# Will this change to a Trainium2 kernel pass its check?

The kernel runs 3 model parts in a row (swinl, vae, smol135) on the 8 cores of one Trainium2 chip. It is written with Tile and Bass and kept as a source tree under src/, which a build step joins into one file. The check builds it, runs it in the instruction-level simulator with the race detector on, and compares the outputs with a reference. The source before the change passes.

## The change

~~~diff
--- a/src/swinl/back.py
+++ b/src/swinl/back.py
@@ -3,22 +3,22 @@
 from src.swinl import ln2, mlp, oproj, out, plan
 from src.vae import plan as vae_plan
 def run(m, sent):
-    st, s, V = m.st, m.s, m.nc.vector
+    st, s = m.st, m.s
     st.wait("sp", sent)
     plan.chunks(m, ("down", 1), ("up", 2), ("down", 2), ("up", 3), ("down", 3))
     m.loads["c1"] = m.stream.send(vae_plan.conv(m, m.v.wc1, "c1"))
-    for g, batch in ((0, 0), (1, 0), (0, 1), (1, 1)):
-        oproj.heads(m, g, batch)
-    pipes.warm(m, 4, 4)
+    for g in range(2):
+        oproj.heads(m, g, 0)
+    pipes.warm(m, 4, 12)
     there = oproj.heads(m, 2, 0)
     st.wait("pe", m.late)
     late, i = consts.columns(m, 1, 5)
     i = st.pe(i)
-    later = oproj.heads(m, 2, 1)
+    for g in range(3):
+        later = oproj.heads(m, g, 1)
     m.projected = later[1]
-    st.wait("dve", there[1], i)
-    V.tensor_copy(m.c.vec1[:], late)
-    h2t, high = ln2.first(m, there)
+    h2t, high = ln2.first(m, there, late, i)
+    pipes.warm(m, 7, 5)
     low, tiles, gelus = mlp.run(m, h2t, high, later)
     m.nc.scalar.preload_act_table_set("sqrt_and_others")
     m.stat, read = out.stats(m, low)
@@ -33,6 +33,5 @@
     m.sent1 = exchange.over(m)
     plan.landed(m, "dve", plan.SEL)
     consts.rope(m)
-    st.wait("pe", gelus)
-    m.x2r = out.save_rest(m, mlp.rest(m, tiles))
+    m.rest = tiles
 
--- a/src/swinl/ln2.py
+++ b/src/swinl/ln2.py
@@ -2,13 +2,15 @@
 from src.common.api import ALU, BF16, IDENT
 from src.common.consts import column
 from src.swinl import oproj
-def first(m, there):
+def first(m, there, late, turned):
     s, st, V, S, P, n = m.s, m.st, m.nc.vector, m.nc.scalar, m.nc.tensor, 100
     (a, _), (b, _) = oproj.spots(m, 0)
     e = norms.token_stats(m, ((a, there[0]), (b, there[1])), s.st2[:n], s.mv2[:n])
     mean, rs = s.mv2[:n, 0:1], s.rs2[:n, 1:2]
     st.wait("act", e)
     e = st.act(norms.deviation(S, s.rs2[:n, 0:1], s.mv2[:n, 1:2], m.c.eps[:n, 0:1]))
+    st.wait("dve", turned)
+    V.tensor_copy(m.c.vec1[:], late)
     st.wait("dve", e)
     e = st.dve(m.nc.vector.reciprocal(rs, s.rs2[:n, 0:1]))
     st.wait("dve", e)
@@ -16,7 +18,6 @@
     low = st.dve(V.tensor_scalar(out=s.h2[:n, 0:384], in0=a, scalar1=mean, scalar2=rs, op0=ALU.subtract, op1=ALU.mult))
     st.wait("act", shift)
     high = st.act(S.activation(out=s.h2[:n, 384:768], in_=b, func=IDENT, scale=rs, bias=s.nb2[:n, :]))
-    S.preload_act_table_set("gelu_apprx_tanh_and_others")
     out = []
     for half, there in enumerate((low, high)):
         st.wait("pe", there)
@@ -31,6 +32,7 @@
             else:
                 i = S.activation(out=s.h2t[:, 3 + f, :], in_=spot(f), func=IDENT, scale=g, bias=b)
         out.append((st.dve, st.act)[half](i))
+    S.preload_act_table_set("gelu_apprx_tanh_and_others")
     return out, high
 def later(m, there):
     s, st, V, n = m.s, m.st, m.nc.vector, 64
--- a/src/swinl/mlp.py
+++ b/src/swinl/mlp.py
@@ -57,6 +57,7 @@
     return st.pe(i), tiles, done[-1]
 def rest(m, tiles):
     s = m.s
+    m.st.wait("pe", *m.loads["rest"])
     for u in range(HIDDEN):
         i = down(m, u, tiles[4:], s.hid, 4)
         if u == 1:
@@ -64,7 +65,7 @@
     return m.st.pe(i)
 def later_up(m, a, b, *there):
     s, st = m.s, m.st
-    st.wait("pe", m.h2tb, m.x2, m.x2r, *there)
+    st.wait("pe", m.h2tb, m.x2, *there)
     for u in range(a, b):
         i = up(m, u, m.bank[LATER[u // 8]][:, 64 * (u % 8) : 64 * (u % 8) + 64], s.h2tb, start=u % 8 == 0)
     return st.pe(i)
--- a/src/swinl/plan.py
+++ b/src/swinl/plan.py
@@ -23,7 +23,9 @@
 def up(m, c):
     return cut(m.s.wup[c][:], rows(m.ins["swinl_w_up"][:, 768 * c : 768 * c + 768]), 3)
 def down(m, c):
-    return cut(m.s.wdn[c][:], rows(m.ins["swinl_w_down"][768 * c : 768 * c + 768, :]), 3)
+    return cut(m.s.wdn[c][:, :, 0:512], rows(m.ins["swinl_w_down"][768 * c : 768 * c + 768, 0:512]), 2)
+def down_rest(m):
+    return [(m.s.wdn[c][:, :, 512:768], rows(m.ins["swinl_w_down"][768 * c : 768 * c + 768, 512:768])) for c in range(4)]
 def chunks(m, *names):
     for name, n in names:
         m.loads[name, n] = m.stream.send((up if name == "up" else down)(m, n))
--- a/src/vae/first.py
+++ b/src/vae/first.py
@@ -1,14 +1,15 @@
 from src.common import exchange, norms, pipes
-from src.swinl import mlp, out
-from src.vae import fold, gn, plan
+from src.swinl import mlp
+from src.swinl import plan as layer1
+from src.vae import gn, plan
 from src.vae.config import FIRST, N, NORM, TILES, WIDE, XS
 def run(m):
     v, st, V, S, P = m.v, m.st, m.nc.vector, m.nc.scalar, m.nc.tensor
     st.wait("sp", m.projected)
     m.biases = m.stream.send(plan.biases(m))
     st.wait("sp", m.sent1)
-    m.loads["k"] = m.stream.send(plan.attention(m, "k"), depth=4)
     m.loads["c2"] = m.stream.send(plan.conv(m, v.wc2, "c2"), depth=4)
+    m.loads["rest"] = m.stream.send(layer1.down_rest(m), depth=4)
     V.memset(v.s1[:, :, XS : XS + 1], 0.0)
     V.memset(v.s2[:, :, XS - 1 : XS], 0.0)
     spots = pipes.pairs(m, FIRST, XS - 1)
@@ -17,7 +18,7 @@
         P.matmul(spots[o], lhsT=v.ct[0:2, 128 * o : 128 * o + 128], rhs=m.c.ones[0:2, 0 : XS - 1], start=o % 2 == 0, stop=False, skip_group_check=True)
     scale = norms.group_scale(m, NORM, v.st1, (m.got["st1"], 16), "vae_g_r1", "vae_b_r1")
     S.preload_act_table_set("silu_and_others")
-    pipes.warm(m, 5, 12)
+    m.up1 = mlp.later_up(m, 0, 8)
     there = gn.activate(m, v.s1, lambda k: v.xs[:, :, k], WIDE, 2, scale, (m.got["tail"], 2), m.x2)
     done = pipes.conv(m, spots, v.wc1, v.s1, [(e, w) for e, w in zip(there, m.loads["c1"])])
     S.preload_act_table_set("sqrt_and_others")
@@ -30,8 +31,6 @@
         send.to_all(v.st2[:, send.r, :], v.sum2[:], m.got["st2"])
         send.finish()
     m.sent2 = exchange.over(m)
-    m.folded = fold.run(m, (2, 3))
-    m.yo = out.rows(m, 6, m.s.yo, out.tiles(m), m.x2, m.x2r)
-    m.up1 = mlp.later_up(m, 0, 8)
+    m.up2 = mlp.later_up(m, 8, 16)
     return spots
 
--- a/src/vae/fold.py
+++ b/src/vae/fold.py
@@ -1,7 +1,7 @@
 from src.common import pipes
 def run(m, banks):
     v, st = m.v, m.st
-    st.wait("pe", m.h2tb, *m.loads["k"])
+    st.wait("pe", *m.loads["k"])
     for n, bank in enumerate(banks):
         ps, e = pipes.flips(m, bank, [v.wk[:, c, 128 * e : 128 * e + 128] for e in (2 * n, 2 * n + 1) for c in range(4)])
         st.wait("dve", e)
--- a/src/vae/queries.py
+++ b/src/vae/queries.py
@@ -6,7 +6,7 @@
 from src.vae.config import ALL, NORM, SCALE, TILES
 def run(m, h):
     v, st, V, P = m.v, m.st, m.nc.vector, m.nc.tensor
-    st.wait("sp", m.sent4, m.conv2)
+    st.wait("sp", m.conv2, *((m.got[f"h{r}"], 2) for r in range(8)))
     m.stream.send(decode_plan.projections(m) + decode_plan.cache(m, "k", range(1, 6)) + decode_plan.cache(m, "v", range(6)) + decode_plan.out(m) + decode_plan.mlp(m))
     V.memset(v.one[0:1, :], 1.0)
     bias = st.dve(V.tensor_copy(v.bk[:], column(m, "vae_b_k", n=4)))
--- a/src/vae/second.py
+++ b/src/vae/second.py
@@ -1,23 +1,21 @@
 from src.common import exchange, norms, pipes
 from src.common.api import IDENT
-from src.smol135 import keys
 from src.smol135 import plan as decode_plan
-from src.swinl import mlp
-from src.vae import gn, plan
+from src.swinl import mlp, out
+from src.vae import fold, gn, plan
 from src.vae.config import ALL, HALO, N, NORM, SECOND, TAIL, TILES, WIDE, XS
 def run(m, first):
     v, st, V, S, P = m.v, m.st, m.nc.vector, m.nc.scalar, m.nc.tensor
     st.wait("sp", m.sent2)
-    m.loads["q"], m.loads["v"], m.loads["o"] = ([e] for e in m.stream.send(plan.attention(m, "q", "v", "o"), depth=4))
+    m.loads["k"], m.loads["q"], m.loads["v"], m.loads["o"] = ([e] for e in m.stream.send(plan.attention(m, "k", "q", "v", "o"), depth=4))
     m.loads["kn"] = m.stream.send(decode_plan.cache(m, "k", range(1)), depth=4)
     scale = norms.group_scale(m, NORM, v.st2, (m.got["st2"], 16), "vae_g_r2", "vae_b_r2")
     spots = pipes.pairs(m, SECOND, XS - 2)
-    st.wait("pe", *m.biases[2:], m.folded)
+    st.wait("pe", *m.biases[2:], m.h2tb)
     for o in range(TILES):
         P.matmul(spots[o], lhsT=v.b2[0:1, 128 * o : 128 * o + 128], rhs=m.c.ones[0:1, 0 : XS - 2], start=o % 2 == 0, stop=False, skip_group_check=True)
         P.matmul(spots[o], lhsT=m.c.eye, rhs=v.xs[:, HALO:XS, o], start=False, stop=False, skip_group_check=True)
     S.preload_act_table_set("silu_and_others")
-    m.up2 = mlp.later_up(m, 8, 16, m.yo)
     there = gn.activate(m, v.s2, lambda k: first[k], WIDE - 2, 1, scale)
     done = pipes.conv(m, spots, v.wc2, v.s2, [(e, w) for e, w in zip(there, m.loads["c2"])])
     S.preload_act_table_set("sqrt_and_others")
@@ -37,6 +35,9 @@
         send.finish()
     m.sent3 = exchange.over(m)
     m.conv2 = done[-1]
-    m.up3 = mlp.later_up(m, 16, 24)
-    keys.save(m, keys.turn(m, 0, (0, 1), m.loads["kn"][0]))
+    rest = mlp.rest(m, m.rest)
+    m.x2r = out.save_rest(m, rest)
+    fold.run(m, (0, 1))
+    m.yo = out.rows(m, 0, m.s.yo, out.tiles(m), m.x2, m.x2r)
+    m.up3 = mlp.later_up(m, 16, 24, m.x2r)
 
~~~

## Review

The diff moves layer 1's rest of the down projection from back.py, and fold.run and out.rows from first.py, into second.py. Where over src are the banks, m.h2tb, m.yo, m.x2r, m.up1 and m.folded set and used?

~~~text
$ grep -rnE 'm\.(bank|h2tb|yo|x2r|x2|rest|up[123]|folded|sent4|late|projected|conv2)\b|LATER|pipes\.(pairs|flips|warm)|fold\.run' src
src/swinl/ln2.py:23:        spot = lambda f: m.bank[4 + half][:].bitcast(BF16)[:, 128 * f : 128 * f + n]
src/swinl/ln2.py:50:    spot = lambda f: m.bank[2][:].bitcast(BF16)[:, n * f : n * f + n]
src/swinl/mlp.py:6:LATER = (5, 6, 7)
src/swinl/mlp.py:36:    tiles = [m.bank[b][:, 100 * k : 100 * k + 100] for b, n in ((6, 4), (7, 2)) for k in range(n)]
src/swinl/mlp.py:43:        ps = m.bank[RING[u % 4]][:, 0:100]
src/swinl/mlp.py:47:            m.h2tb = ln2.turn(m, h2b, x1b[1])
src/swinl/mlp.py:67:    st.wait("pe", m.h2tb, m.x2, m.x2r, *there)
src/swinl/mlp.py:69:        i = up(m, u, m.bank[LATER[u // 8]][:, 64 * (u % 8) : 64 * (u % 8) + 64], s.h2tb, start=u % 8 == 0)
src/swinl/mlp.py:76:        out.append(gelu(m, u, m.bank[LATER[u // 8]][:, 64 * (u % 8) : 64 * (u % 8) + 64], m.s.hidb))
src/swinl/mlp.py:80:    spots = [m.bank[LATER[0]][:, 64 * f : 64 * f + 64] for f in range(6)]
src/swinl/front.py:41:    m.late = m.latesem, 16 * len(late)
src/swinl/attn.py:6:    return m.bank[u % 4][:, 0:320]
src/swinl/attn.py:40:    ps = m.bank[4 + j][:].bitcast(BF16)
src/swinl/attn.py:45:            ps, col = m.bank[7][:].bitcast(BF16), col - 512
src/swinl/attn.py:55:    out, ps = s.pt[:, p % 4, j, first : first + n], m.bank[7 if dve else 4 + j][:].bitcast(BF16)[:, 0:n]
src/swinl/attn.py:69:                out = m.bank[bank][32 * i : 32 * i + 32, :]
src/swinl/attn.py:75:    m.nc.scalar.activation(out=m.s.ln[:], in_=m.bank[7][:, 0:320], func=LN).then_inc(l.act, 1)
src/swinl/attn.py:85:    V.tensor_tensor(out=s.mix[g][:], in0=m.bank[6][:, 0:320], in1=s.rec[:, g % 2, :], op=ALU.mult).then_inc(l.dve, 1)
src/swinl/back.py:12:    pipes.warm(m, 4, 4)
src/swinl/back.py:14:    st.wait("pe", m.late)
src/swinl/back.py:18:    m.projected = later[1]
src/swinl/back.py:25:    m.x2 = out.save(m, read)
src/swinl/back.py:29:        st.wait("pool", m.x2)
src/swinl/back.py:37:    m.x2r = out.save_rest(m, mlp.rest(m, tiles))
src/swinl/qkv.py:12:    bank = m.bank[PROJECT_BANK[name if name[0] == "V" else name[0]]]
src/swinl/qkv.py:25:    bank = m.bank[PROJECT_BANK[name.upper() if name[0] == "v" else name[0].upper()]]
src/swinl/out.py:8:        i = V.bn_stats(out=s.st1[:, 6 * k : 6 * k + 6], in_=m.bank[6][:, 100 * k + HALO : 100 * k + HALO + BLOCK])
src/swinl/out.py:13:    return m.st.act(m.nc.scalar.activation(out=m.v.xs[:, 0:100, :].rearrange("p t k -> p k t"), in_=m.bank[6][:, 0:400].rearrange("p (k t) -> p k t", k=4), func=COPY))
src/swinl/out.py:16:    return m.st.act(m.nc.scalar.activation(out=m.s.xr[:].rearrange("p k t -> p (k t)"), in_=m.bank[7][:, 0:200], func=COPY))
src/swinl/out.py:19:    ps = m.bank[bank][:n, 0:384].bitcast(BF16)
src/swinl/ln1.py:38:            ps = m.bank[f][:, 0:160].bitcast(BF16)
src/swinl/ln1.py:48:        ps, g, b = m.bank[f][:, 0:160].bitcast(BF16), s.gb[:, 0, f : f + 1], s.gb[:, 1, f : f + 1]
src/swinl/oproj.py:4:    return [(m.bank[2 * batch + c][: TOKENS[batch], 0:384], slice(384 * c, 384 * c + 384)) for c in range(2)]
src/vae/first.py:7:    st.wait("sp", m.projected)
src/vae/first.py:14:    spots = pipes.pairs(m, FIRST, XS - 1)
src/vae/first.py:20:    pipes.warm(m, 5, 12)
src/vae/first.py:21:    there = gn.activate(m, v.s1, lambda k: v.xs[:, :, k], WIDE, 2, scale, (m.got["tail"], 2), m.x2)
src/vae/first.py:33:    m.folded = fold.run(m, (2, 3))
src/vae/first.py:34:    m.yo = out.rows(m, 6, m.s.yo, out.tiles(m), m.x2, m.x2r)
src/vae/first.py:35:    m.up1 = mlp.later_up(m, 0, 8)
(93 lines in all)
~~~

The grep gave bank 6 and 7 for layer 1's output tiles and banks 5, 6, 7 for the later up products; it was cut at 40 lines of 93, so the list is incomplete. From the mlp.py hits: which banks, tiles and waits do run, rest, later_up and what follows use?

~~~text
$ cat -n src/swinl/mlp.py | sed -n '1,80p'
1	from src.common.api import ALU, GELU
2	from src.common.consts import column
3	from src.swinl import ln2, oproj, plan
4	from src.swinl.config import HIDDEN
5	RING = (4, 5, 0, 1)
6	LATER = (5, 6, 7)
7	def split(m, batch, x1, *there):
8	    s, st, V, out = m.s, m.st, m.nc.vector, []
9	    for (ps, cols), e in zip(oproj.spots(m, batch), there):
10	        n = ps.shape[0]
11	        st.wait("dve", e)
12	        st.wait("dve", st.dve(V.tensor_copy(x1[:n, 0, cols], ps)))
13	        out.append(st.dve(V.tensor_tensor(out=x1[:n, 1, cols], in0=ps, in1=x1[:n, 0, cols], op=ALU.subtract)))
14	    return out
15	def up(m, u, ps, src, start=True):
16	    for k in range(6):
17	        i = m.nc.tensor.matmul(ps, lhsT=m.s.wup[u // 6][:, k, 128 * (u % 6) : 128 * (u % 6) + 128], rhs=src[:, k, :], start=start and k == 0, stop=k == 5, skip_group_check=True)
18	    return i
19	def down(m, u, spots, hid, first):
20	    for k, out in enumerate(spots):
21	        f = first + k
22	        i = m.nc.tensor.matmul(out, lhsT=m.s.wdn[u // 6][:, u % 6, 128 * f : 128 * f + 128], rhs=hid[:, u, :], start=u == 0 and k == 0, stop=u == HIDDEN - 1, skip_group_check=True)
23	    return i
24	def residual(m, spots, x1, first):
25	    P, n = m.nc.tensor, spots[0].shape[1]
26	    plan.landed(m, "pe", plan.BD)
27	    for k, out in enumerate(spots):
28	        cols = slice(128 * (first + k), 128 * (first + k) + 128)
29	        for part in range(2):
30	            P.matmul(out, lhsT=x1[:n, part, cols], rhs=m.c.eye[:n, :n], start=False, stop=False, skip_group_check=True)
31	        P.matmul(out, lhsT=m.s.bd[0:1, cols], rhs=m.c.ones[0:1, 0:n], start=False, stop=False, skip_group_check=True)
32	def gelu(m, u, ps, hid):
33	    return m.st.act(m.nc.scalar.activation(out=hid[:, u, :], in_=ps, func=GELU, bias=column(m, "swinl_b_up", u)))
34	def run(m, h2t, high, later):
35	    s, st = m.s, m.st
36	    tiles = [m.bank[b][:, 100 * k : 100 * k + 100] for b, n in ((6, 4), (7, 2)) for k in range(n)]
37	    x1 = split(m, 0, s.x1, high, high)
38	    h2b = ln2.later(m, later)
39	    x1b = split(m, 1, s.x1b, h2b, h2b)
40	    done = []
41	    for u in range(HIDDEN):
42	        st.wait("pe", *(h2t if u == 0 else x1[u - 2 : u - 1] if u in (2, 3) else done[u - 4 : u - 3] if u >= 4 else ()), *m.loads["up", u // 6])
43	        ps = m.bank[RING[u % 4]][:, 0:100]
44	        st.wait("act", st.pe(up(m, u, ps, s.h2t)))
45	        done.append(gelu(m, u, ps, s.hid))
46	        if u == 18:
47	            m.h2tb = ln2.turn(m, h2b, x1b[1])
48	        if u >= 2:
49	            st.wait("pe", done[u - 2], *m.loads["down", (u - 2) // 6])
50	            down(m, u - 2, tiles[:4], s.hid, 0)
51	            if u == 8:
52	                st.wait("pe", *x1)
53	                residual(m, tiles[:4], s.x1, 0)
54	    for u in (HIDDEN - 2, HIDDEN - 1):
55	        st.wait("pe", done[u])
56	        i = down(m, u, tiles[:4], s.hid, 0)
57	    return st.pe(i), tiles, done[-1]
58	def rest(m, tiles):
59	    s = m.s
60	    for u in range(HIDDEN):
61	        i = down(m, u, tiles[4:], s.hid, 4)
62	        if u == 1:
63	            residual(m, tiles[4:], s.x1, 4)
64	    return m.st.pe(i)
65	def later_up(m, a, b, *there):
66	    s, st = m.s, m.st
67	    st.wait("pe", m.h2tb, m.x2, m.x2r, *there)
68	    for u in range(a, b):
69	        i = up(m, u, m.bank[LATER[u // 8]][:, 64 * (u % 8) : 64 * (u % 8) + 64], s.h2tb, start=u % 8 == 0)
70	    return st.pe(i)
71	def later_gelu(m, banks):
72	    m.nc.scalar.preload_act_table_set("gelu_apprx_tanh_and_others")
73	    out = []
74	    for u in range(HIDDEN):
75	        m.st.wait("act", banks[u // 8])
76	        out.append(gelu(m, u, m.bank[LATER[u // 8]][:, 64 * (u % 8) : 64 * (u % 8) + 64], m.s.hidb))
77	    return out
78	def later_down(m, hidden, a, b):
79	    s, st = m.s, m.st
80	    spots = [m.bank[LATER[0]][:, 64 * f : 64 * f + 64] for f in range(6)]
~~~

save_rest and rows lie in src/swinl/out.py; the diff moves their calls to second.py. Which bank, tiles and transposes does out.rows use, and what does each wait cover there?

~~~text
$ cat -n src/swinl/out.py | sed -n '1,60p'
1	from src.common.api import BF16, COPY
2	from src.common.cores import BLOCK, HALO
3	from src.vae import gn
4	def stats(m, there):
5	    s, st, V = m.s, m.st, m.nc.vector
6	    st.wait("dve", there)
7	    for k in range(4):
8	        i = V.bn_stats(out=s.st1[:, 6 * k : 6 * k + 6], in_=m.bank[6][:, 100 * k + HALO : 100 * k + HALO + BLOCK])
9	    read = st.dve(i)
10	    return gn.moments(m, s.st1[:], BLOCK, s.m2[:], s.sum[:], read), read
11	def save(m, there):
12	    m.st.wait("act", there)
13	    return m.st.act(m.nc.scalar.activation(out=m.v.xs[:, 0:100, :].rearrange("p t k -> p k t"), in_=m.bank[6][:, 0:400].rearrange("p (k t) -> p k t", k=4), func=COPY))
14	def save_rest(m, there):
15	    m.st.wait("act", there)
16	    return m.st.act(m.nc.scalar.activation(out=m.s.xr[:].rearrange("p k t -> p (k t)"), in_=m.bank[7][:, 0:200], func=COPY))
17	def rows(m, bank, out, tiles, *there, on="dve"):
18	    st, n = m.st, tiles[0].shape[1]
19	    ps = m.bank[bank][:n, 0:384].bitcast(BF16)
20	    st.wait("pe", *there)
21	    for f, tile in enumerate(tiles):
22	        i = m.nc.tensor.transpose(out=ps[:, 128 * f : 128 * f + 128], in_=tile, identity=m.c.eye)
23	    st.wait(on, st.pe(i))
24	    if on == "act":
25	        return st.act(m.nc.scalar.activation(out=out[:n, :], in_=ps, func=COPY))
26	    return st.dve(m.nc.vector.tensor_copy(out[:n, :], ps))
27	def tiles(m):
28	    own = slice(HALO, HALO + BLOCK)
29	    return [m.v.xs[:, own, f] for f in range(4)] + [m.s.xr[:, f, own] for f in range(2)]
~~~

The hunks of back.py, first.py and fold.py show calls of warm, pairs and flips. Which bank does each helper write, in which order, and what does it wait for before overwriting a bank?

~~~text
$ cat -n src/common/pipes.py | sed -n '1,70p'
1	from src.common.api import BF16
2	def dense(m, spots, w, *sources):
3	    st, out = m.st, []
4	    for o in range(4):
5	        at = 0
6	        for src in sources:
7	            n = src.shape[2]
8	            for k in range(4):
9	                i = m.nc.tensor.matmul(spots[o][:, at : at + n], lhsT=w[:, k, 128 * o : 128 * o + 128], rhs=src[:, k, :], start=k == 0, stop=k == 3)
10	            at += n
11	        out.append(st.pe(i))
12	    return out
13	def pairs(m, banks, n):
14	    return [m.bank[banks[o // 2]][:, 256 * (o % 2) : 256 * (o % 2) + n] for o in range(4)]
15	def conv(m, spots, w, src, there):
16	    st, P, n, out = m.st, m.nc.tensor, spots[0].shape[1], []
17	    for k in range(4):
18	        st.wait("pe", *there[k])
19	        for o in range(4):
20	            for j in range(3):
21	                i = P.matmul(spots[o], lhsT=w[:, k, j, 128 * o : 128 * o + 128], rhs=src[:, k, j : j + n], start=False, stop=k == 3 and j == 2, skip_group_check=True)
22	            if k == 3 and o % 2:
23	                out.append(st.pe(i))
24	    return out
25	def flips(m, bank, blocks):
26	    ps = m.bank[bank][: blocks[0].shape[1]].bitcast(BF16)
27	    for n, block in enumerate(blocks):
28	        i = m.nc.tensor.transpose(out=ps[:, 128 * n : 128 * n + 128], in_=block, identity=m.c.eye)
29	    return ps[:, 0 : 128 * len(blocks)], m.st.pe(i)
30	def warm(m, bank, n, start=True):
31	    for _ in range(n):
32	        m.nc.tensor.matmul(m.bank[bank][:, 256:512], lhsT=m.c.eye, rhs=m.c.tab16[:], start=start, stop=True, skip_group_check=True)
~~~

mlp.rest accumulates in bank 7, columns 0 to 199; out.rows transposes into whichever bank is passed, waiting only on the events passed; flips and warm wait for nothing. The second.py hunk passes banks (0, 1) to fold.run and then 0 to out.rows: which engine reads the fold banks, and does PE wait for it?

~~~text
$ cat -n src/vae/fold.py | sed -n '1,20p'
1	from src.common import pipes
2	def run(m, banks):
3	    v, st = m.v, m.st
4	    st.wait("pe", m.h2tb, *m.loads["k"])
5	    for n, bank in enumerate(banks):
6	        ps, e = pipes.flips(m, bank, [v.wk[:, c, 128 * e : 128 * e + 128] for e in (2 * n, 2 * n + 1) for c in range(4)])
7	        st.wait("dve", e)
8	        e = st.dve(m.nc.vector.tensor_copy(v.wkt[:, 2 * n : 2 * n + 2, :].rearrange("p e c -> p (e c)"), ps))
9	    return e
~~~

The second.py hunk places rest, fold and rows after exchange.over: what stands around them, and which banks and events does the stage use before?

~~~text
$ cat -n src/vae/second.py | sed -n '1,50p'
1	from src.common import exchange, norms, pipes
2	from src.common.api import IDENT
3	from src.smol135 import keys
4	from src.smol135 import plan as decode_plan
5	from src.swinl import mlp
6	from src.vae import gn, plan
7	from src.vae.config import ALL, HALO, N, NORM, SECOND, TAIL, TILES, WIDE, XS
8	def run(m, first):
9	    v, st, V, S, P = m.v, m.st, m.nc.vector, m.nc.scalar, m.nc.tensor
10	    st.wait("sp", m.sent2)
11	    m.loads["q"], m.loads["v"], m.loads["o"] = ([e] for e in m.stream.send(plan.attention(m, "q", "v", "o"), depth=4))
12	    m.loads["kn"] = m.stream.send(decode_plan.cache(m, "k", range(1)), depth=4)
13	    scale = norms.group_scale(m, NORM, v.st2, (m.got["st2"], 16), "vae_g_r2", "vae_b_r2")
14	    spots = pipes.pairs(m, SECOND, XS - 2)
15	    st.wait("pe", *m.biases[2:], m.folded)
16	    for o in range(TILES):
17	        P.matmul(spots[o], lhsT=v.b2[0:1, 128 * o : 128 * o + 128], rhs=m.c.ones[0:1, 0 : XS - 2], start=o % 2 == 0, stop=False, skip_group_check=True)
18	        P.matmul(spots[o], lhsT=m.c.eye, rhs=v.xs[:, HALO:XS, o], start=False, stop=False, skip_group_check=True)
19	    S.preload_act_table_set("silu_and_others")
20	    m.up2 = mlp.later_up(m, 8, 16, m.yo)
21	    there = gn.activate(m, v.s2, lambda k: first[k], WIDE - 2, 1, scale)
22	    done = pipes.conv(m, spots, v.wc2, v.s2, [(e, w) for e, w in zip(there, m.loads["c2"])])
23	    S.preload_act_table_set("sqrt_and_others")
24	    for k in range(TILES):
25	        st.wait("dve", done[k // 2])
26	        i = V.bn_stats(out=v.st3l[:, 6 * k : 6 * k + 6], in_=spots[k][:, 0:N])
27	        if k % 2:
28	            e = st.dve(i)
29	            st.wait("act", e)
30	            for j in (k - 1, k):
31	                S.activation(out=v.xin[:, j, 0:N], in_=spots[j][:, 0:N], func=IDENT)
32	                m.xin = st.act(S.activation(out=v.xin[:, j, N:ALL], in_=spots[j][:, WIDE : WIDE + TAIL], func=IDENT))
33	    e = gn.moments(m, v.st3l[:], N, v.m2[:], v.sum3[:], e)
34	    st.wait("pool", e)
35	    for send in exchange.sends(m):
36	        send.to_all(v.st3[:, send.r, :], v.sum3[:], m.got["st3"])
37	        send.finish()
38	    m.sent3 = exchange.over(m)
39	    m.conv2 = done[-1]
40	    m.up3 = mlp.later_up(m, 16, 24)
41	    keys.save(m, keys.turn(m, 0, (0, 1), m.loads["kn"][0]))
~~~

The earlier grep was cut after line 35 of src/vae/first.py. Where is the wait and event helper defined, which banks do FIRST and SECOND name, and where are the wdn and yo tiles placed or used?

~~~text
$ grep -rnE 'def (wait|pe|dve|act|pool)\b|^(FIRST|SECOND)|"(wdn|wk|wk2|xr|yo|hid|hidb|x1|bd|wq|wv|wo|wc2|kn|wf|h2tb)"|(wk|xr|yo|wdn)\b *=|\.(yo|folded|sent4|rest|bd)\b' src
src/swinl/mlp.py:31:        P.matmul(out, lhsT=m.s.bd[0:1, cols], rhs=m.c.ones[0:1, 0:n], start=False, stop=False, skip_group_check=True)
src/swinl/plan.py:21:    out = [(s.bo[0:1, :], line("b_o"))] + cut(s.wo[:], rows(i["swinl_w_o"]), 2) + [(s.bd[0:1, :], line("b_down"))]
src/swinl/back.py:37:    m.x2r = out.save_rest(m, mlp.rest(m, tiles))
src/vae/first.py:33:    m.folded = fold.run(m, (2, 3))
src/vae/first.py:34:    m.yo = out.rows(m, 6, m.s.yo, out.tiles(m), m.x2, m.x2r)
src/vae/queries.py:9:    st.wait("sp", m.sent4, m.conv2)
src/vae/config.py:5:FIRST, SECOND, NORM = (0, 1), (2, 3), 4
src/vae/rows.py:10:    return st.act(m.nc.scalar.activation(out=v.yo[:N, :], in_=ps, func=COPY))
src/vae/normed.py:22:    m.sent4 = exchange.over(m)
src/vae/second.py:12:    m.loads["kn"] = m.stream.send(decode_plan.cache(m, "k", range(1)), depth=4)
src/vae/second.py:15:    st.wait("pe", *m.biases[2:], m.folded)
src/vae/second.py:20:    m.up2 = mlp.later_up(m, 8, 16, m.yo)
src/vae/second.py:41:    keys.save(m, keys.turn(m, 0, (0, 1), m.loads["kn"][0]))
src/schedule.py:41:    exchange.collect(m, m.y0, [(lambda r: m.y0[96 * cores.BLOCKS[r] : 96 * cores.BLOCKS[r] + 96, :], s.yo[:96, :]), (lambda r: m.y0[768 + 64 * r : 832 + 64 * r, :], s.yob[:64, :])])
src/schedule.py:42:    store(m, 0, m.y0, [(slice(0, 96), s.yo[:96, :]), (slice(768, 832), s.yob[:64, :])], [slice(96, 768), slice(832, 1280)])
src/schedule.py:45:    exchange.collect(m, m.y1, [(lambda r: m.y1[96 * cores.BLOCKS[r] : 96 * cores.BLOCKS[r] + 96, :], v.yo[:96, :])])
src/schedule.py:46:    store(m, 1, m.y1, [(slice(0, 96), v.yo[:96, :])], [slice(96, 768)])
src/schedule.py:50:    m.nc.sync.dma_start(out=m.outs[2][:, :], in_=d.yo[:16, 0:576])
src/common/arena.py:94:    for n, k in (("bias", 3), ("mix", 3), ("ma", 3), ("wup", 4), ("wdn", 4)):
src/common/order.py:21:    def pe(self, instruction):
src/common/order.py:23:    def act(self, instruction):
src/common/order.py:25:    def dve(self, instruction):
src/common/order.py:27:    def pool(self, instruction):
src/common/order.py:29:    def wait(self, name, *events):
src/smol135/mlp.py:44:    return st.dve(V.tensor_copy(d.yo[:N, :], ps))
~~~

fold.py line 8 reads each fold bank on DVE; its event was m.folded, awaited at second.py line 15 before. FIRST is (0, 1), SECOND (2, 3). New rows in bank 0 awaits just m.x2 and m.x2r. Does the order helper, or anything it calls, add a wait for that DVE read?

~~~text
$ cat -n src/common/order.py | sed -n '1,60p'
1	from collections import namedtuple
2	Lanes = namedtuple("Lanes", "pe act dve pool")
3	def lanes(m, name):
4	    return Lanes(*(m.tc.alloc_semaphore(f"{name}_{e}") for e in Lanes._fields))
5	def whole(tensors):
6	    return [t[:] for t in tensors]
7	class Steps:
8	    def __init__(self, m, l):
9	        nc = m.nc
10	        self.lanes = l
11	        self.engines = dict(pe=nc.tensor, act=nc.scalar, dve=nc.vector, pool=nc.gpsimd, sp=nc.sync)
12	        self.count = dict.fromkeys(Lanes._fields, 0)
13	        self.known = {e: {} for e in self.engines}
14	        self.told = {}
15	    def step(self, name, instruction):
16	        sem = getattr(self.lanes, name)
17	        instruction.then_inc(sem, 1)
18	        self.count[name] += 1
19	        self.told[id(sem), self.count[name]] = dict(self.known[name])
20	        return sem, self.count[name]
21	    def pe(self, instruction):
22	        return self.step("pe", instruction)
23	    def act(self, instruction):
24	        return self.step("act", instruction)
25	    def dve(self, instruction):
26	        return self.step("dve", instruction)
27	    def pool(self, instruction):
28	        return self.step("pool", instruction)
29	    def wait(self, name, *events):
30	        known = self.known[name]
31	        for sem, n in events:
32	            if known.get(id(sem), 0) < n:
33	                self.engines[name].wait_ge(sem, n)
34	                known[id(sem)] = n
35	                for k, v in self.told.get((id(sem), n), {}).items():
36	                    known[k] = max(known.get(k, 0), v)
37	    def skip(self, **counts):
38	        for name, n in counts.items():
39	            self.count[name] += n
40	    def last(self, name):
41	        return getattr(self.lanes, name), self.count[name]
~~~

The grep pointed to src/common/arena.py line 94 for the wup and wdn tiles. Which tiles of the VAE and of the decode share their bytes with wdn, hid, x1, bd or wk?

~~~text
$ cat -n src/common/arena.py | sed -n '1,80p'
1	from src.common.api import BF16, F32, U8
2	SBUF_BYTES = 207 * 1024
3	B, F = BF16, F32
4	CONST = [
5	    ("c_tab32", F, 384), ("c_tab16", B, 256), ("c_ones", B, 128), ("c_ones32", F, 128), ("c_eps", F, 3),
6	    ("c_rows0", B, 128), ("c_vec0", F, 6), ("c_rows1", B, 128), ("c_vec1", F, 88), ("c_edge", F, 2), ("c_sel", F, 8), ("c_newmask", F, 36),
7	    ("v_xs", B, 118, 4), ("v_st1", F, 8, 8), ("v_st2", F, 8, 8), ("v_st3", F, 8, 8), ("d_rt", F, 2, 2, 2),
8	]
9	ATT = [
10	    ("s_x", B, 3, 768), ("s_h", B, 3, 768), ("s_ht", B, 6, 320), ("s_wq", B, 6, 384), ("s_wk", B, 6, 384), ("s_wv", B, 6, 384),
11	    ("s_bias0", B, 4, 576), ("s_bias1", B, 4, 576), ("s_bias2", B, 4, 576), ("s_bv", B, 384),
12	    ("s_qt", B, 3, 320), ("s_qz", B, 3, 4, 320), ("s_kt", B, 3, 320), ("s_v", B, 3, 384), ("s_p", B, 15, 384), ("s_mx", F, 32),
13	    ("s_pt", B, 4, 2, 1024), ("s_ln", F, 320), ("s_rec", F, 2, 320), ("s_st", F, 3, 2, 6), ("s_mv", F, 3, 2), ("s_rs", F, 6), ("s_gb16", B, 2, 6), ("s_gb", F, 2, 6),
14	]
15	CONVS = [("v_wc1", B, 4, 3, 512), ("v_wc2", B, 4, 3, 512)]
16	CONVS_NEXT = [("d_w3", B, 5, 960), ("d_wo", B, 9, 576), ("d_wg", B, 5, 192), ("d_wu", B, 5, 192)]
17	ATT_NEXT = [
18	    ("v_wk", B, 4, 512), ("v_wkt", B, 4, 512), ("v_wq", B, 4, 512), ("v_wv", B, 4, 512), ("v_wo", B, 4, 512),
19	    ("d_kn", B, 6, 11, 128), ("d_vn", B, 6, 11, 128), ("v_ht", B, 8, 4, 96), ("v_xin", F, 4, 112),
20	]
21	BACK_FIRST = [("s_wo", B, 6, 768)]
22	BACK_NEXT = [
23	    ("v_s1", B, 4, 119), ("v_s2", B, 4, 118), ("v_ct", B, 512), ("v_b2", B, 512), ("v_st2l", F, 24), ("v_st3l", F, 24), ("v_m2", F, 4, 2), ("v_sum2", F, 8), ("v_sum3", F, 8),
24	    ("v_mom", F, 8), ("v_d", F, 4), ("v_sd", F, 4), ("v_ng", F, 4), ("v_sc", F, 4), ("v_sh", F, 4), ("v_h", B, 4, 96), ("v_h8", B, 4, 16), ("v_qt", B, 4, 112), ("v_q2", B, 4, 112),
25	    ("v_row", B, 112), ("v_bk", B, 4), ("v_one", B, 384),
26	]
27	BACK = [
28	    ("s_mix0", B, 320), ("s_mix1", B, 320), ("s_mix2", B, 320), ("s_ma0", B, 2, 100), ("s_ma1", B, 2, 100), ("s_ma2", B, 2, 100), ("s_mb", B, 3, 2, 64),
29	    ("s_xo", B, 768), ("s_xob", B, 768), ("s_bo", B, 768), ("s_bd", B, 768), ("s_h2", B, 768), ("s_h2b", B, 768), ("s_h2t", B, 6, 100), ("s_h2tb", B, 6, 64),
30	    ("s_x1", B, 2, 768), ("s_x1b", B, 2, 768), ("s_hid", B, 24, 100), ("s_hidb", B, 24, 64), ("s_st2", F, 2, 6), ("s_mv2", F, 2), ("s_rs2", F, 2), ("s_nb2", F, 1),
31	    ("s_st2b", F, 2, 6), ("s_mv2b", F, 2), ("s_rs2b", F, 1), ("s_xr", B, 2, 100), ("s_yb", B, 6, 64), ("s_yo", B, 768), ("s_yob", B, 768), ("s_st1", F, 24), ("s_m2", F, 4, 2), ("s_sum", F, 8), ("s_nil", F, 8),
32	]
33	UP = [(f"s_wup{c}", B, 6, 768) for c in range(4)]
34	UP_NEXT = [
35	    ("v_hn", B, 8, 512), ("v_p", B, 768), ("v_mx", F, 4), ("v_rec", F, 112), ("v_pt", B, 8, 112), ("v_ph", B, 4, 112), ("v_mix", B, 4, 112), ("v_yt", B, 4, 112), ("v_yo", B, 512),
36	    ("d_wd", B, 2, 576), ("d_raw", B, 896), ("d_swap", B, 896), ("d_vnew", B, 3, 2, 64), ("d_sc", F, 12, 36), ("d_e", B, 12, 36), ("d_qa", F, 3, 18), ("d_qr", B, 2, 9, 2), ("d_kr", B, 3, 2),
37	    ("d_nx", F, 18), ("d_mx", F, 18), ("d_m18", F, 1), ("d_dg", F, 18), ("d_mb", F, 18), ("d_es", F, 18), ("d_rec", F, 18), ("d_rs2", F, 18, 2), ("d_un", F, 18, 2), ("d_mix", B, 2, 9),
38	    ("d_x", F, 5, 2), ("d_sq", B, 80), ("d_r", F, 32), ("d_t", F, 80), ("d_h", B, 80), ("d_x1", F, 5, 2), ("d_x1all", F, 8, 10),
39	    ("d_hid", B, 32), ("d_gs", F, 32), ("d_part", F, 80), ("d_parts", F, 8, 80), ("d_tot", F, 80), ("d_y2", B, 80), ("d_yo", B, 640),
40	]
41	DOWN = [(f"s_wdn{c}", B, 6, 768) for c in range(4)]
42	STRETCHES = (((CONST,),), ((ATT,), (((CONVS,), (CONVS_NEXT,)), ATT_NEXT)), ((BACK_FIRST,), (BACK_NEXT,)), ((BACK,),), ((UP,), (UP_NEXT,)), ((DOWN,),))
43	class Owner:
44	    def __init__(self, used):
45	        self._used, self._named = used, {}
46	    def name(self, name, value, *tensors):
47	        self._named[name] = value, tensors
48	    def __getattr__(self, name):
49	        value, tensors = self._named[name]
50	        for t in tensors:
51	            self._used[t.name] = t
52	        return value
53	class Banks(list):
54	    def __init__(self, banks, used):
55	        super().__init__(banks)
56	        self._used = used
57	    def __getitem__(self, n):
58	        bank = super().__getitem__(n)
59	        self._used[bank.name] = bank
60	        return bank
61	def size(entry):
62	    n = 4 if entry[1] == F32 else 2
63	    for d in entry[2:]:
64	        n *= d
65	    return -(-n // 32) * 32
66	def draw(m, stack):
67	    nc = m.nc
68	    stack.enter_context(nc.sbuf_tensor("arena", [128, SBUF_BYTES], U8))
69	    base = nc.sbuf_base - SBUF_BYTES
70	    m.used, m.placed = {}, {}
71	    for owner in "csvd":
72	        setattr(m, owner, Owner(m.used))
73	    def lay(entries, at):
74	        for e in entries:
75	            t = nc.alloc_sbuf_tensor_at(e[0], [128, *e[2:]], e[1], offset=base + at)
76	            getattr(m, e[0][0]).name(e[0][2:], t, t)
77	            m.placed[t.name] = t
78	            at += size(e)
79	        return at
80	    def stretch(uses, at):
~~~

The second.py lines show keys.save and keys.turn on banks 0 and 1 at line 41, a call the diff removes. Who else turns the kn keys, and who uses the load of kn, wkt, the later up events and later_down?

~~~text
$ grep -rnE 'keys\.|"kn"|wkt|later_(gelu|down)|up[123]\b|\.kt\b|fold\b|def (turn|save)' src
src/swinl/ln2.py:47:def turn(m, h, free):
src/swinl/mlp.py:71:def later_gelu(m, banks):
src/swinl/mlp.py:78:def later_down(m, hidden, a, b):
src/swinl/attn.py:22:        i = P.matmul(out, lhsT=s.qz[:, g, h % 4, 128 * t : 128 * t + n], rhs=s.kt[:, g, :], start=False, stop=True)
src/swinl/qkv.py:31:        q.activation(out=s.kt[:, n, :], in_=bank[:, 0:320], func=IDENT, bias=column(m, "swinl_b_k", n)).then_inc(l.act, 1)
src/swinl/out.py:11:def save(m, there):
src/swinl/out.py:14:def save_rest(m, there):
src/vae/first.py:3:from src.vae import fold, gn, plan
src/vae/first.py:33:    m.folded = fold.run(m, (2, 3))
src/vae/first.py:35:    m.up1 = mlp.later_up(m, 0, 8)
src/vae/queries.py:13:    hidden = mlp.later_gelu(m, (m.up1, m.up2, m.up3))
src/vae/queries.py:20:    there = pipes.dense(m, spots, v.wkt, v.qt)
src/vae/fold.py:8:        e = st.dve(m.nc.vector.tensor_copy(v.wkt[:, 2 * n : 2 * n + 2, :].rearrange("p e c -> p (e c)"), ps))
src/vae/attend.py:15:    st.wait("act", mlp.later_down(m, hidden, 0, HIDDEN))
src/vae/second.py:12:    m.loads["kn"] = m.stream.send(decode_plan.cache(m, "k", range(1)), depth=4)
src/vae/second.py:20:    m.up2 = mlp.later_up(m, 8, 16, m.yo)
src/vae/second.py:40:    m.up3 = mlp.later_up(m, 16, 24)
src/vae/second.py:41:    keys.save(m, keys.turn(m, 0, (0, 1), m.loads["kn"][0]))
src/common/arena.py:18:    ("v_wk", B, 4, 512), ("v_wkt", B, 4, 512), ("v_wq", B, 4, 512), ("v_wv", B, 4, 512), ("v_wo", B, 4, 512),
src/smol135/attn.py:4:    def turn(j, banks, *there):
src/smol135/attn.py:5:        turned[j] = keys.turn(m, j, banks, *there)
src/smol135/attn.py:6:    def save(j, *on):
src/smol135/attn.py:7:        saved.append((j, keys.save(m, turned[j], on)))
src/smol135/scores.py:15:            i = P.matmul(m.bank[cached][:, at : at + COLS], lhsT=d.kt[:, j, t, :], rhs=q(j), start=True, stop=True)
src/smol135/prep.py:3:    st.wait("pool", m.up3, m.conv2)
src/smol135/keys.py:3:def turn(m, j, banks, *there):
src/smol135/keys.py:5:    return [(m.d.kt[:, j, a:b, :].rearrange("p t k -> p (t k)"), *pipes.flips(m, bank, [m.d.kn[:, j, t, :] for t in range(a, b)])) for a, b, bank in ((0, 8, banks[0]), (8, 11, banks[1]))]
src/smol135/keys.py:6:def save(m, turned, on=("dve", "act")):
~~~

Order.py adds no wait beyond those passed, and BACK and DOWN stand as own stretches in arena.py, apart from the VAE weights. The grep showed one keys.turn for j = 0, in second.py, removed by the diff, and others behind smol135/attn.py line 4. Does that file turn the keys of j = 0?

~~~text
$ cat -n src/smol135/attn.py | sed -n '1,45p'
1	from src.smol135 import keys, mix, project, rms, rope, scores
2	def run(m):
3	    d, turned, saved = m.d, {}, []
4	    def turn(j, banks, *there):
5	        turned[j] = keys.turn(m, j, banks, *there)
6	    def save(j, *on):
7	        saved.append((j, keys.save(m, turned[j], on)))
8	        return saved[-1][1]
9	    turn(1, (2, 3))
10	    turn(2, (6, 7))
11	    low = save(1, "act")
12	    e = project.tokens(m)
13	    as4 = lambda t: t.rearrange("p (r f b) -> p r f b", r=1, b=2)
14	    e = rms.run(m, 0, d.x[:].unsqueeze(1), "smol135_g_a", as4(d.h[:, 0:10]), e, fill=lambda: low.extend(save(1, "dve")))
15	    m.nc.scalar.preload_act_table_set("exp_and_others")
16	    turn(3, (4, 5))
17	    high = save(2, "dve", "act")
18	    raw, swap, vnew = project.project(m, 1, e)
19	    both = save(3, "dve", "act")
20	    turn(4, (2, 3), *low)
21	    turn(5, (6, 7), *high)
22	    e = rope.run(m, (4, 5), raw, swap, *both)
23	    low, high = save(4, "dve", "act"), save(5, "dve", "act")
24	    e = scores.scores(m, 0, 1, e, turned={4: low, 5: high})
25	    halves = scores.softmax(m, 0, (5, 4), e)
26	    e = mix.mix(m, 3, 4, halves, vnew)
27	    return mix.out(m, 5, e)
~~~

The arena lines name the d tiles but no d_kt in the range printed, and the grep showed m.up1 to m.up3 awaited in queries.py. Which waits does queries.py make ahead of its loads and of its uses of wkt and the PSUM banks, now that m.sent4 is dropped?

~~~text
$ cat -n src/vae/queries.py | sed -n '1,40p'
1	from src.common import pipes
2	from src.common.api import ALU
3	from src.common.consts import column
4	from src.smol135 import plan as decode_plan
5	from src.swinl import mlp
6	from src.vae.config import ALL, NORM, SCALE, TILES
7	def run(m, h):
8	    v, st, V, P = m.v, m.st, m.nc.vector, m.nc.tensor
9	    st.wait("sp", m.sent4, m.conv2)
10	    m.stream.send(decode_plan.projections(m) + decode_plan.cache(m, "k", range(1, 6)) + decode_plan.cache(m, "v", range(6)) + decode_plan.out(m) + decode_plan.mlp(m))
11	    V.memset(v.one[0:1, :], 1.0)
12	    bias = st.dve(V.tensor_copy(v.bk[:], column(m, "vae_b_k", n=4)))
13	    hidden = mlp.later_gelu(m, (m.up1, m.up2, m.up3))
14	    spots = [m.bank[o][:, 0:ALL] for o in range(TILES)]
15	    st.wait("pe", *h, m.xin, *m.loads["q"])
16	    for o, e in enumerate(pipes.dense(m, spots, v.wq, v.h, v.h8)):
17	        st.wait("dve", e)
18	        q = st.dve(V.tensor_scalar(out=v.qt[:, o, :], in0=spots[o], scalar1=column(m, "vae_b_q", o), scalar2=None, op0=ALU.add))
19	    st.wait("pe", q, bias)
20	    there = pipes.dense(m, spots, v.wkt, v.qt)
21	    row = m.bank[NORM][0:1, 0:ALL]
22	    for e in range(TILES):
23	        i = P.matmul(row, lhsT=v.bk[:, e : e + 1], rhs=v.qt[:, e, :], start=e == 0, stop=e == TILES - 1)
24	    there.append(st.pe(i))
25	    for o, e in enumerate(there):
26	        st.wait("dve", e)
27	        out, ps = (v.q2[:, o, :], spots[o]) if o < TILES else (v.row[0:1, :], row)
28	        q2 = st.dve(V.tensor_scalar(out=out, in0=ps, scalar1=SCALE, scalar2=None, op0=ALU.mult))
29	    return q2, hidden
~~~

The attn.py lines turn keys 1 to 5, not 0, and queries.py lines 19-20 put the wkt reads behind a DVE event. The place of kt was not shown: open. Does the check report the unordered accesses to bank 0?

## Verdict

1. The change moves fold.run and out.rows from first.py to second.py, on banks (0, 1) and 0 instead of (2, 3) and 6. 2. fold.py lines 6-8: PE transposes wk into bank 0, then DVE copies that bank into v.wkt; the same follows for bank 1. Before out.rows, PE does not wait for either copy. 3. Before, out.rows wrote bank 6, away from the fold banks, and second.py line 15 waited for m.folded before PE wrote SECOND = (2, 3). 4. Now out.rows follows at once in bank 0. Its PE wait (out.py line 20) covers m.x2 and m.x2r, both ACT events (out.py lines 13 and 16), and m.x2r was issued before the fold. order.py lines 29-36 add no other wait. PE can therefore transpose into bank 0 while DVE reads it: a data race, the heaviest risk. 5. Banks 0 and 1 against first[k]: conv waits for the activations of every k (pipes.py line 18), likely closing the earlier reads. 6. Bank 7: m.up3 now waits for m.x2r, which reads columns 0-199, so this is closed. 7. wdn, hid, x1 and bd lie in the BACK and DOWN stretches, apart from the VAE weights (arena.py line 42). 8. Open: keys.turn for j = 0 is removed and attn.py lines 9-21 turn 1 to 5, so a bad read of kt is likely later, after the race. The dropped m.sent4 wait and the order of the new loads also stay open.

Forecast: data race.

## The check

~~~text
tile_stack_swinl_vae_smol135.py: 44 modules, 1630 lines
E   concourse.bass_interp.WorkerRaceCondition: Worker process crashed during simulation: 1 (exit code 1), 2 (exit code 1), 3 (exit code 1), 4 (exit code 1), 5 (exit code 1), 6 (exit code 1), 7 (exit code 1), 8 (exit code 1)
E   Worker 1 raised bass_rust.PsumBankConflict: PSUM bank conflict (core 0): DVE READ(bank0) and the earlier PE WRITE(bank0) both use PSUM bank 0, partitions 0-31, and nothing orders them: the earlier instruction is PE instruction #972 and engine DVE is only synchronized with PE instructions through #961. Two engines may not access one 2048-byte PSUM bank within the same 32-partition quadrant at the same time, reads included and whether or not their bytes overlap (here partitions 0-95 on PE and 0-127 on DVE): the bank is one single-ported RAM per partition and the hardware does not arbitrate. On trn2 the NEFF runs to completion and NRT reports TRAINIUM_NC_ERROR_TYPE_PSUM_COLLISION (NRT_EXEC_COMPLETED_WITH_ERR, code 1004), a colliding read can return corrupted data and a colliding Activation or DVE write is mostly dropped; measured for every pairing of a PE write, an Activation read or write and a DVE read or write in one block, clean across quadrants and across banks. Order the two with a semaphore wait, or put them on different banks. (neuron-cc's scheduler fences such pairs, in a p
E   Prior Instruction I-6270 :  PE Matmult out=[dt.bfloat16@bank0_set+256:[[1024, 96], [1, 128]]] in=[dt.bfloat16@timed_kernel/c_tab16_95_set:[[256, 128], [1, 128]], dt.bfloat16@timed_kernel/v_xs_106_set+10:[[472, 128], [4, 96]]] start_tensor_calc=True stop_tensor_calc=True is_transpose=True tile_size=(128, 128) tile_position=(0, 0)  layer=timed_kernel
E   Current Instruction I-6256 : DVE TensorCopy wait:S[a_pe]>=104 out=[dt.bfloat16@timed_kernel/v_wkt_142_set:[[2048, 128], [1, 1024]]] in=[dt.bfloat16@bank0_set:[[1024, 128], [1, 1024]]]  update:S[a_dve]++1 layer=timed_kernel
E   Prior WRITE AP: PhysicalAccessPattern(ap=[[1024, 96], [1, 128]], offset=256, dtype=dt.bfloat16, dynamic_ap_info=None, memref='bank0', memsetref='bank0_set', shape_register=None, bass_ap=None)
E   Current READ AP: PhysicalAccessPattern(ap=[[1024, 128], [1, 1024]], offset=0, dtype=dt.bfloat16, dynamic_ap_info=None, memref='bank0', memsetref='bank0_set', shape_register=None, bass_ap=None)
E   Prior Instruction Traceback:
E     File "test_sim_stack_swinl_vae_smol135.py", line 1161, in test_tile_stack_swinl_vae_smol135
E       _rtest()
E     File "test_sim_stack_swinl_vae_smol135.py", line 867, in test_tile_stack_swinl_vae_smol135
E       _ret = tile_stack_swinl_vae_smol135_kernel(tc, ins, outs)
E     File "src/main.py:21, in tile_stack_swinl_vae_smol135_kernel
E       schedule__run(tc, ins, outs)
E     File "src/schedule.py:26, in schedule__run
E       schedule__layers(m)
E     File "src/schedule.py:40, in schedule__layers
E       schedule__section(m, 0, "layers", schedule__through_vae)
E     File "src/schedule.py:31, in schedule__section
E       stages(m)
E     File "src/schedule.py:53, in schedule__through_vae
E       vae_second__run(m, vae_first__run(m))
E     File "src/vae/second.py:41, in vae_second__run
E       m.yo = swinl_out__rows(m, 0, m.s.yo, swinl_out__tiles(m), m.x2, m.x2r)
E     File "src/swinl/out.py:22, in swinl_out__rows
E       i = m.nc.tensor.transpose(out=ps[:, 128 * f : 128 * f + 128], in_=tile, identity=m.c.eye)
E   Current Instruction Traceback:
E     File "test_sim_stack_swinl_vae_smol135.py", line 1161, in test_tile_stack_swinl_vae_smol135
E       _rtest()
E     File "test_sim_stack_swinl_vae_smol135.py", line 867, in test_tile_stack_swinl_vae_smol135
E       _ret = tile_stack_swinl_vae_smol135_kernel(tc, ins, outs)
E     File "src/main.py:21, in tile_stack_swinl_vae_smol135_kernel
E       schedule__run(tc, ins, outs)
E     File "src/schedule.py:26, in schedule__run
E       schedule__layers(m)
E     File "src/schedule.py:40, in schedule__layers
E       schedule__section(m, 0, "layers", schedule__through_vae)
E     File "src/schedule.py:31, in schedule__section
E       stages(m)
E     File "src/schedule.py:53, in schedule__through_vae
E       vae_second__run(m, vae_first__run(m))
...
E       vae_fold__run(m, (0, 1))
E     File "src/vae/fold.py:8, in vae_fold__run
E       e = st.dve(m.nc.vector.tensor_copy(v.wkt[:, 2 * n : 2 * n + 2, :].rearrange("p e c -> p (e c)"), ps))
E   (The other workers' errors are in this exception's `raised`, and on stderr.)
1 failed
~~~

## Finding the cause

The check did report it: DVE's read of bank 0 at fold.py line 8 conflicts with PE's transpose from out.py line 22, called at second.py line 41. In the changed second.py, what stands around that call, and is keys.turn still there?

~~~text
$ cat -n src/vae/second.py | sed -n '1,50p'
1	from src.common import exchange, norms, pipes
2	from src.common.api import IDENT
3	from src.smol135 import plan as decode_plan
4	from src.swinl import mlp, out
5	from src.vae import fold, gn, plan
6	from src.vae.config import ALL, HALO, N, NORM, SECOND, TAIL, TILES, WIDE, XS
7	def run(m, first):
8	    v, st, V, S, P = m.v, m.st, m.nc.vector, m.nc.scalar, m.nc.tensor
9	    st.wait("sp", m.sent2)
10	    m.loads["k"], m.loads["q"], m.loads["v"], m.loads["o"] = ([e] for e in m.stream.send(plan.attention(m, "k", "q", "v", "o"), depth=4))
11	    m.loads["kn"] = m.stream.send(decode_plan.cache(m, "k", range(1)), depth=4)
12	    scale = norms.group_scale(m, NORM, v.st2, (m.got["st2"], 16), "vae_g_r2", "vae_b_r2")
13	    spots = pipes.pairs(m, SECOND, XS - 2)
14	    st.wait("pe", *m.biases[2:], m.h2tb)
15	    for o in range(TILES):
16	        P.matmul(spots[o], lhsT=v.b2[0:1, 128 * o : 128 * o + 128], rhs=m.c.ones[0:1, 0 : XS - 2], start=o % 2 == 0, stop=False, skip_group_check=True)
17	        P.matmul(spots[o], lhsT=m.c.eye, rhs=v.xs[:, HALO:XS, o], start=False, stop=False, skip_group_check=True)
18	    S.preload_act_table_set("silu_and_others")
19	    there = gn.activate(m, v.s2, lambda k: first[k], WIDE - 2, 1, scale)
20	    done = pipes.conv(m, spots, v.wc2, v.s2, [(e, w) for e, w in zip(there, m.loads["c2"])])
21	    S.preload_act_table_set("sqrt_and_others")
22	    for k in range(TILES):
23	        st.wait("dve", done[k // 2])
24	        i = V.bn_stats(out=v.st3l[:, 6 * k : 6 * k + 6], in_=spots[k][:, 0:N])
25	        if k % 2:
26	            e = st.dve(i)
27	            st.wait("act", e)
28	            for j in (k - 1, k):
29	                S.activation(out=v.xin[:, j, 0:N], in_=spots[j][:, 0:N], func=IDENT)
30	                m.xin = st.act(S.activation(out=v.xin[:, j, N:ALL], in_=spots[j][:, WIDE : WIDE + TAIL], func=IDENT))
31	    e = gn.moments(m, v.st3l[:], N, v.m2[:], v.sum3[:], e)
32	    st.wait("pool", e)
33	    for send in exchange.sends(m):
34	        send.to_all(v.st3[:, send.r, :], v.sum3[:], m.got["st3"])
35	        send.finish()
36	    m.sent3 = exchange.over(m)
37	    m.conv2 = done[-1]
38	    rest = mlp.rest(m, m.rest)
39	    m.x2r = out.save_rest(m, rest)
40	    fold.run(m, (0, 1))
41	    m.yo = out.rows(m, 0, m.s.yo, out.tiles(m), m.x2, m.x2r)
42	    m.up3 = mlp.later_up(m, 16, 24, m.x2r)
~~~

The hunk dropped the keys call of second.py. Over src, where are keys turned or saved, and where is kt or the kn load read, in the changed tree?

~~~text
$ grep -rnE 'keys\.|"kn"|d\.kt|d_kt|turned|m\.yo\b|m\.sent4|m\.folded|m\.rest\b' src
src/swinl/ln2.py:5:def first(m, there, late, turned):
src/swinl/ln2.py:12:    st.wait("dve", turned)
src/swinl/back.py:36:    m.rest = tiles
src/vae/normed.py:22:    m.sent4 = exchange.over(m)
src/vae/attend.py:19:    scores, turned, best = [m.bank[b][:ALL, 0:384] for b in SCORES], [], []
src/vae/attend.py:27:        turned += [rows_of_h(m, n) for n in (2 * c, 2 * c + 1)]
src/vae/attend.py:36:        e, out, ps = turned[n]
src/vae/attend.py:52:        e, out, ps = turned[n]
src/vae/second.py:11:    m.loads["kn"] = m.stream.send(decode_plan.cache(m, "k", range(1)), depth=4)
src/vae/second.py:38:    rest = mlp.rest(m, m.rest)
src/vae/second.py:41:    m.yo = out.rows(m, 0, m.s.yo, out.tiles(m), m.x2, m.x2r)
src/common/softmax.py:9:    turned, out = m.bank[banks[0]][0:n, 0:128], m.bank[banks[1]][:, 0:n]
src/common/softmax.py:10:    e = st.pe(P.transpose(out=turned, in_=mx, identity=eye))
src/common/softmax.py:12:    e = st.dve(V.tensor_reduce(out=col[:n, :], in_=turned, axis=X, op=ALU.max))
src/smol135/attn.py:3:    d, turned, saved = m.d, {}, []
src/smol135/attn.py:5:        turned[j] = keys.turn(m, j, banks, *there)
src/smol135/attn.py:7:        saved.append((j, keys.save(m, turned[j], on)))
src/smol135/attn.py:24:    e = scores.scores(m, 0, 1, e, turned={4: low, 5: high})
src/smol135/rope.py:5:    turned = []
src/smol135/rope.py:11:        turned.append(st.pe(i))
src/smol135/rope.py:14:    st.wait("act", turned[0])
src/smol135/rope.py:15:    st.wait("dve", turned[1])
src/smol135/scores.py:4:def scores(m, cached, new, *there, turned):
src/smol135/scores.py:12:        st.wait("pe", *turned.get(j, ()))
src/smol135/scores.py:15:            i = P.matmul(m.bank[cached][:, at : at + COLS], lhsT=d.kt[:, j, t, :], rhs=q(j), start=True, stop=True)
src/smol135/keys.py:5:    return [(m.d.kt[:, j, a:b, :].rearrange("p t k -> p (t k)"), *pipes.flips(m, bank, [m.d.kn[:, j, t, :] for t in range(a, b)])) for a, b, bank in ((0, 8, banks[0]), (8, 11, banks[1]))]
src/smol135/keys.py:6:def save(m, turned, on=("dve", "act")):
src/smol135/keys.py:8:    for (out, ps, there), engine in zip(turned, ("dve", "act")):
~~~

The trace ran the stages from schedule.py line 53. Which stages follow second.py, and in which order?

~~~text
$ cat -n src/schedule.py | sed -n '22,80p'
22	        consts.place(m)
23	        nc = m.nc
24	        m.y0, m.y1 = nc.dram_tensor("y0_all", [1280, 768], BF16), nc.dram_tensor("y1_all", [768, 512], BF16)
25	        with tc.manual_schedule(engines={mybir.EngineType.Pool, mybir.EngineType.SP}):
26	            layers(m)
27	def section(m, n, name, stages):
28	    m.st, done = order.Steps(m, m.lanes[n]), {}
29	    m.used.clear()
30	    with m.tc.tile_critical(name=name, done=done):
31	        stages(m)
32	        for lane in order.Lanes._fields:
33	            if m.st.count[lane]:
34	                done[m.st.last(lane)] = order.whole(m.used.values())
35	        if n == 0:
36	            for event, views in m.stream.finished().items():
37	                done.setdefault(event, []).extend(views)
38	def layers(m):
39	    s, v, d = m.s, m.v, m.d
40	    section(m, 0, "layers", through_vae)
41	    exchange.collect(m, m.y0, [(lambda r: m.y0[96 * cores.BLOCKS[r] : 96 * cores.BLOCKS[r] + 96, :], s.yo[:96, :]), (lambda r: m.y0[768 + 64 * r : 832 + 64 * r, :], s.yob[:64, :])])
42	    store(m, 0, m.y0, [(slice(0, 96), s.yo[:96, :]), (slice(768, 832), s.yob[:64, :])], [slice(96, 768), slice(832, 1280)])
43	    section(m, 1, "decode_attn", decode_attn.run)
44	    exchange.gather(m, d.x1all, d.x1[:].rearrange("p f b -> p (f b)"), "R p f -> S p R f")
45	    exchange.collect(m, m.y1, [(lambda r: m.y1[96 * cores.BLOCKS[r] : 96 * cores.BLOCKS[r] + 96, :], v.yo[:96, :])])
46	    store(m, 1, m.y1, [(slice(0, 96), v.yo[:96, :])], [slice(96, 768)])
47	    section(m, 2, "decode_mlp", decode_mlp.share)
48	    exchange.reduce_to_first(m, d.parts, d.part)
49	    section(m, 3, "decode_total", decode_mlp.total)
50	    m.nc.sync.dma_start(out=m.outs[2][:, :], in_=d.yo[:16, 0:576])
51	def through_vae(m):
52	    swinl_back.run(m, swinl_front.run(m))
53	    second.run(m, first.run(m))
54	    h = normed.run(m)
55	    decode_prep.run(m)
56	    q2, hidden = queries.run(m, h)
57	    yt = attend.run(m, q2, hidden)
58	    vae_rows.run(m, 0, yt)
59	def store(m, n, there, own, others):
60	    for arm in m.tc.SwitchCoreId([mybir.EngineType.SP], n=exchange.ARMS):
61	        if arm.logical % 8 == 0:
62	            for rows, mine in own:
63	                m.nc.sync.dma_start(out=m.outs[n][rows, :], in_=mine)
64	            for rows in others:
65	                m.nc.sync.dma_start(out=m.outs[n][rows, :], in_=there[rows, :])
~~~

The second.py hunk defines m.sent3 before the moved work. What does the next VAE stage, in normed.py, wait for once fold and rows have run in banks 0 and 1?

~~~text
$ cat -n src/vae/normed.py | sed -n '1,40p'
1	from src.common import exchange, norms
2	from src.common.api import ALU, IDENT
3	from src.vae.config import ALL, N, NORM, TILES
4	def run(m):
5	    v, st, V, S = m.v, m.st, m.nc.vector, m.nc.scalar
6	    scale = norms.group_scale(m, NORM, v.st3, (m.got["st3"], 16), "vae_g_at", "vae_b_at")
7	    st.wait("dve", scale, m.xin)
8	    st.wait("act", scale, m.xin)
9	    out = []
10	    for h, a, b in ((v.h, 0, N), (v.h8, N, ALL)):
11	        for k in range(TILES):
12	            sc, sh = v.sc[:, k : k + 1], v.sh[:, k : k + 1]
13	            if k < 2:
14	                i = V.tensor_scalar(out=h[:, k, :], in0=v.xin[:, k, a:b], scalar1=sc, scalar2=sh, op0=ALU.mult, op1=ALU.add)
15	            else:
16	                j = S.activation(out=h[:, k, :], in_=v.xin[:, k, a:b], func=IDENT, scale=sc, bias=sh)
17	        out += [st.dve(i), st.act(j)]
18	    st.wait("pool", *out[:2])
19	    for send in exchange.sends(m):
20	        send.to_all(v.ht[:, send.r, :, :].rearrange("p k t -> p (k t)"), v.h[:].rearrange("p k t -> p (k t)"), m.got[f"h{send.r}"])
21	        send.finish()
22	    m.sent4 = exchange.over(m)
23	    return out
~~~

normed.py waits on m.xin and schedule.py runs prep after it, but no line so far turns keys of j = 0 in the changed tree. Which keys does keys.turn handle, and with what sources and waits?

~~~text
$ cat -n src/smol135/keys.py | sed -n '1,20p'
1	from src.common import pipes
2	from src.common.api import COPY
3	def turn(m, j, banks, *there):
4	    m.st.wait("pe", *there)
5	    return [(m.d.kt[:, j, a:b, :].rearrange("p t k -> p (t k)"), *pipes.flips(m, bank, [m.d.kn[:, j, t, :] for t in range(a, b)])) for a, b, bank in ((0, 8, banks[0]), (8, 11, banks[1]))]
6	def save(m, turned, on=("dve", "act")):
7	    st, events = m.st, []
8	    for (out, ps, there), engine in zip(turned, ("dve", "act")):
9	        if engine in on:
10	            st.wait(engine, there)
11	            if engine == "dve":
12	                events.append(st.dve(m.nc.vector.tensor_copy(out, ps)))
13	            else:
14	                events.append(st.act(m.nc.scalar.activation(out=out, in_=ps, func=COPY)))
15	    return events
~~~

The grep showed d.kt read at scores.py line 15. Do the scores loop over j = 0, so that its keys must have been turned before?

~~~text
$ cat -n src/smol135/scores.py | sed -n '1,30p'
1	from src.common import softmax as rows
2	from src.common.api import ALU, EXP, X, XY
3	from src.smol135.config import BLOCKS, COLS, PAIRS
4	def scores(m, cached, new, *there, turned):
5	    d, st, V, P = m.d, m.st, m.nc.vector, m.nc.tensor
6	    q = lambda j: d.qr[:, j // 3, 3 * (j % 3) : 3 * (j % 3) + 3, :].rearrange("p g c -> p (g c)")
7	    st.wait("pe", *there)
8	    for j in range(PAIRS):
9	        i = P.matmul(m.bank[new][0:2, COLS * j : COLS * j + COLS], lhsT=d.kr[:, j % 3, :], rhs=q(j), start=True, stop=True)
10	    e = st.pe(i)
11	    for j in range(PAIRS):
12	        st.wait("pe", *turned.get(j, ()))
13	        for t in range(BLOCKS):
14	            at = 36 * t + COLS * j
15	            i = P.matmul(m.bank[cached][:, at : at + COLS], lhsT=d.kt[:, j, t, :], rhs=q(j), start=True, stop=True)
16	    old = st.pe(i)
17	    st.wait("dve", e)
18	    e = st.dve(V.tensor_tensor(out=d.sc[0:2, BLOCKS, :], in0=m.bank[new][0:2, 0:36], in1=m.c.newmask[0:2, :], op=ALU.add))
19	    st.wait("dve", e)
20	    V.tensor_reduce(out=d.nx[0:2, :], in_=d.sc[0:2, BLOCKS, :].rearrange("p (j c) -> p j c", c=2), axis=X, op=ALU.max)
21	    st.wait("dve", old)
22	    e = st.dve(V.tensor_reduce(out=d.mx[:], in_=m.bank[cached][:, 0:396].rearrange("p (t j c) -> p j t c", t=BLOCKS, c=2), axis=XY, op=ALU.max))
23	    st.wait("dve", e)
24	    return st.dve(V.tensor_tensor(out=d.mx[0:2, :], in0=d.mx[0:2, :], in1=d.nx[0:2, :], op=ALU.max))
25	def softmax(m, cached, banks, there):
26	    d, st, V, S = m.d, m.st, m.nc.vector, m.nc.scalar
27	    top, e = rows.spread_max(m, d.mx[:], 18, banks, d.m18, d.dg, there)
28	    st.wait("dve", e)
29	    st.wait("dve", st.dve(V.tensor_copy(d.mb[:], top)))
30	    spread = lambda n: d.mb[:].unsqueeze(1).unsqueeze(3).broadcast_to([128, n, 18, 2])
~~~

The schedule runs attend after queries, and the grep showed rows_of_h there. Does attend.py turn keys of j = 0, and what does it wait for before overwriting banks and before v.ht?

~~~text
$ cat -n src/vae/attend.py | sed -n '1,75p'
1	from src.common import pipes, softmax
2	from src.common.api import ALU, BF16, COPY, IDENT
3	from src.common.consts import column
4	from src.swinl import mlp
5	from src.swinl import out as layer1
6	from src.swinl.config import HIDDEN
7	from src.vae.config import ALL, N, TILES
8	SCORES, ROWS, TURNED, SUMS, HERE = (1, 2), (0, 3, 4, 6), (7, 5), 1, (2, 3, 4, 6)
9	def rows_of_h(m, n):
10	    v = m.v
11	    ps, e = pipes.flips(m, ROWS[n], [v.ht[:, r, k, :] for r in (2 * n, 2 * n + 1) for k in range(4)])
12	    return e, v.hn[:N, 2 * n : 2 * n + 2, :].rearrange("p r c -> p (r c)"), ps
13	def run(m, q2, hidden):
14	    v, st, V, S, P = m.v, m.st, m.nc.vector, m.nc.scalar, m.nc.tensor
15	    st.wait("act", mlp.later_down(m, hidden, 0, HIDDEN))
16	    yb = st.act(S.activation(out=m.s.yb[:].rearrange("p f t -> p (f t)"), in_=m.bank[mlp.LATER[0]][:, 0:384], func=COPY))
17	    S.preload_act_table_set("exp_and_others")
18	    st.wait("pe", q2)
19	    scores, turned, best = [m.bank[b][:ALL, 0:384] for b in SCORES], [], []
20	    for c, ps in enumerate(scores):
21	        P.matmul(ps, lhsT=v.row[0:1, :], rhs=v.one[0:1, :], start=True, stop=False, skip_group_check=True)
22	        for r in range(4 * c, 4 * c + 4):
23	            st.wait("pe", (m.got[f"h{r}"], 2))
24	            for k in range(TILES):
25	                i = P.matmul(ps[:, 96 * (r % 4) : 96 * (r % 4) + 96], lhsT=v.q2[:, k, :], rhs=v.ht[:, r, k, :], start=False, stop=k == TILES - 1, skip_group_check=True)
26	        e = st.pe(i)
27	        turned += [rows_of_h(m, n) for n in (2 * c, 2 * c + 1)]
28	        if c == 0:
29	            m.yob = layer1.rows(m, 5, m.s.yob, [m.s.yb[:, f, :] for f in range(6)], yb, on="act")
30	        st.wait("dve", e)
31	        best.append(softmax.neg_max(V, v.mx[:ALL, c : c + 1], ps))
32	    st.wait("dve", st.dve(best[1]))
33	    top = st.dve(V.tensor_tensor(out=v.mx[:ALL, 2:3], in0=v.mx[:ALL, 0:1], in1=v.mx[:ALL, 1:2], op=ALU.min))
34	    rows = []
35	    for n in (0, 1, 2, 3):
36	        e, out, ps = turned[n]
37	        if n < 2:
38	            st.wait("dve", e)
39	            rows.append(st.dve(V.tensor_copy(out, ps)))
40	    st.wait("act", top)
41	    st.wait("pe", m.yob)
42	    for c in range(2):
43	        e = st.act(softmax.exp(S, v.p[:ALL, 384 * c : 384 * c + 384], scores[c], v.mx[:ALL, 2:3]))
44	        st.wait("pe", e)
45	        ps = m.bank[TURNED[c]][:N, 0 : 2 * ALL].bitcast(BF16)
46	        for t in range(4):
47	            i = P.transpose(out=ps[:, ALL * t : ALL * t + ALL], in_=v.p[:ALL, N * (4 * c + t) : N * (4 * c + t) + N], identity=m.c.eye[:ALL, :ALL])
48	        st.wait("dve", st.pe(i))
49	        pt = st.dve(V.tensor_copy(v.pt[:N, 4 * c : 4 * c + 4, :].rearrange("p t q -> p (t q)"), ps))
50	        rows.append(pt)
51	    for n in (2, 3):
52	        e, out, ps = turned[n]
53	        st.wait("act", e)
54	        rows.append(st.act(S.activation(out=out, in_=ps, func=COPY)))
55	    st.wait("pe", *rows)
56	    sums = m.bank[SUMS][:, 0:ALL]
57	    for t in range(8):
58	        i = P.matmul(sums, lhsT=m.c.ones[:N, :], rhs=v.pt[:N, t, :], start=t == 0, stop=t == 7)
59	    st.wait("dve", st.pe(i))
60	    rec = st.dve(V.reciprocal(v.rec[:], sums))
61	    here = [m.bank[b][:, 0:ALL] for b in HERE]
62	    for c in range(TILES):
63	        for t in range(8):
64	            i = P.matmul(here[c], lhsT=v.hn[:N, t, 128 * c : 128 * c + 128], rhs=v.pt[:N, t, :], start=t == 0, stop=t == 7)
65	        st.wait("dve", st.pe(i), rec)
66	        ph = st.dve(V.tensor_tensor(out=v.ph[:, c, :], in0=here[c], in1=v.rec[:], op=ALU.mult))
67	    st.wait("pe", ph, *m.loads["v"])
68	    spots = [m.bank[b][:, 0:ALL] for b in (7, 5, 0, 1)]
69	    mix = [None, None]
70	    for o, e in enumerate(pipes.dense(m, spots, v.wv, v.ph)):
71	        b = column(m, "vae_b_v", o)
72	        st.wait(("dve", "act")[o % 2], e)
73	        if o % 2 == 0:
74	            mix[0] = st.dve(V.tensor_scalar(out=v.mix[:, o, :], in0=spots[o], scalar1=b, scalar2=None, op0=ALU.add))
75	        else:
~~~

No stage read so far turns the keys of j = 0. Which files of src import keys or name kn or kt?

~~~text
$ grep -rnE '\bkeys\b|\bkn\b|\bkt\b|_kt"|\btold\b' src
src/swinl/attn.py:22:        i = P.matmul(out, lhsT=s.qz[:, g, h % 4, 128 * t : 128 * t + n], rhs=s.kt[:, g, :], start=False, stop=True)
src/swinl/qkv.py:31:        q.activation(out=s.kt[:, n, :], in_=bank[:, 0:320], func=IDENT, bias=column(m, "swinl_b_k", n)).then_inc(l.act, 1)
src/vae/second.py:11:    m.loads["kn"] = m.stream.send(decode_plan.cache(m, "k", range(1)), depth=4)
src/common/arena.py:12:    ("s_qt", B, 3, 320), ("s_qz", B, 3, 4, 320), ("s_kt", B, 3, 320), ("s_v", B, 3, 384), ("s_p", B, 15, 384), ("s_mx", F, 32),
src/common/arena.py:93:    m.d.name("kt", m.d.kn, m.d.kn)
src/common/order.py:14:        self.told = {}
src/common/order.py:19:        self.told[id(sem), self.count[name]] = dict(self.known[name])
src/common/order.py:35:                for k, v in self.told.get((id(sem), n), {}).items():
src/smol135/attn.py:1:from src.smol135 import keys, mix, project, rms, rope, scores
src/smol135/attn.py:5:        turned[j] = keys.turn(m, j, banks, *there)
src/smol135/attn.py:7:        saved.append((j, keys.save(m, turned[j], on)))
src/smol135/rope.py:12:    keys = d.kr[0:64, :, :].rearrange("p h b -> p b h")
src/smol135/rope.py:13:    jobs = ((0, 1, HEADS, d.qr[0:64, :, :, 0], 1), (1, 0, HEADS, d.qr[64:128, :, :, 1], 1), (0, 10, 3, keys, 0))
src/smol135/plan.py:2:    t, src = (m.d.kn if n == "k" else m.d.vn), m.ins[f"smol135_{n}_past"]
src/smol135/scores.py:15:            i = P.matmul(m.bank[cached][:, at : at + COLS], lhsT=d.kt[:, j, t, :], rhs=q(j), start=True, stop=True)
src/smol135/keys.py:5:    return [(m.d.kt[:, j, a:b, :].rearrange("p t k -> p (t k)"), *pipes.flips(m, bank, [m.d.kn[:, j, t, :] for t in range(a, b)])) for a, b, bank in ((0, 8, banks[0]), (8, 11, banks[1]))]
~~~

The last grep lists the lines of src with the names keys, kn or kt: no turn of j = 0 remains, while arena.py line 93 makes kt the same tensor as kn. This patch orders the fold and the rows, and restores that turn behind m.yo. What does the check say?

PsumBankConflict: DVE's copy from bank 0 (fold.py line 8) and PE's transposes into bank 0 (out.py line 22) are unordered. The change calls fold.run(m, (0, 1)) at second.py line 40 and drops its returned event; out.rows at line 41 then writes bank 0 after waiting for m.x2 and m.x2r, ACT events issued before the fold. The patch makes the rows wait for the fold's last DVE event. A second loss stands in the same hunk: keys.turn and keys.save for j = 0 were dropped. arena.py line 93 makes kt the tensor kn, and attn.py turns 1 to 5, so those keys would stay unturned and scores likely be wrong. The turn returns on banks 0 and 1, behind the DVE event m.yo, which also follows both fold copies.

~~~diff
--- a/src/vae/second.py
+++ b/src/vae/second.py
@@ -1,5 +1,6 @@
 from src.common import exchange, norms, pipes
 from src.common.api import IDENT
+from src.smol135 import keys
 from src.smol135 import plan as decode_plan
 from src.swinl import mlp, out
 from src.vae import fold, gn, plan
@@ -37,7 +38,8 @@
     m.conv2 = done[-1]
     rest = mlp.rest(m, m.rest)
     m.x2r = out.save_rest(m, rest)
-    fold.run(m, (0, 1))
-    m.yo = out.rows(m, 0, m.s.yo, out.tiles(m), m.x2, m.x2r)
+    folded = fold.run(m, (0, 1))
+    m.yo = out.rows(m, 0, m.s.yo, out.tiles(m), m.x2, m.x2r, folded)
     m.up3 = mlp.later_up(m, 16, 24, m.x2r)
+    keys.save(m, keys.turn(m, 0, (0, 1), m.loads["kn"][0], m.yo))
 
~~~

The conflict on bank 0 should be gone, since PE waits for the DVE copies before the rows and for m.yo before the keys. The check likely passes; the dropped wait for m.sent4 in queries.py was not closed and is the remaining doubt.

~~~text
tile_stack_swinl_vae_smol135.py: 44 modules, 1632 lines
Relative error of output 0 in the simulator: 3.999e-03
Relative error of output 1 in the simulator: 4.591e-03
Relative error of output 2 in the simulator: 5.544e-03
1 passed
~~~

The fix was run again with one part left out at a time (lines of the changed kernel):
- src/vae/second.py:3: needed; without it: E   NameError: name 'keys' is not defined
- src/vae/second.py:40: needed; without it: E   concourse.bass_interp.WorkerRaceCondition: Worker process crashed during simulation: 1 (exit code 1), 2 (exit code 1), 3 (exit code 1), 4 (exit code 1), 5 (exit code 1), 6 (exit code 1), 7 (exit c
- src/vae/second.py:43: needed; without it: E   AssertionError: relative error 5.019056e-02 > 2e-2 in output 2

## Why

In the changed src/vae/second.py, fold.run transposed wk into banks 0 and 1 on PE, and DVE copied each bank to v.wkt. out.rows then transposed into bank 0 on PE after waiting only for m.x2 and m.x2r, both ACT events. The check reported a PsumBankConflict between that PE write and the DVE copy. With the fold's event passed to out.rows and the keys of j = 0 turned again, the check passed. With the part at second.py:40 left out, WorkerRaceCondition returned, its details cut off in print; without the keys line, output 2 had relative error 5.019056e-02, a second fault of the same hunk.

In these runs, reusing a fold bank failed when PE did not wait for DVE's copy, and held when PE waited for the fold's event, as SECOND's matmuls did with m.folded before the change.

Read before the verdict: src/swinl/mlp.py:1-80, src/swinl/out.py:1-60, src/common/pipes.py:1-70, src/vae/fold.py:1-20, src/vae/second.py:1-50, src/common/order.py:1-60, src/common/arena.py:1-80, src/smol135/attn.py:1-45, src/vae/queries.py:1-40.
